# Will this change to a Trainium2 kernel pass its check?

The kernel runs 3 model parts in a row (pythia1b, helium, granmoe) on the 8 cores of one Trainium2 chip. It is written with Tile and Bass and kept as a source tree under src/, which a build step joins into one file. The check builds it, runs it in the instruction-level simulator with the race detector on, and compares the outputs with a reference. The source before the change passes.

## The change

~~~diff
--- a/src/granmoe/body.py
+++ b/src/granmoe/body.py
@@ -32,6 +32,6 @@
     finish.residual(k, 6)
 def late_rows(k):
     p_finish.open_late(k, (5, 0))
-    warm_wide(k, 6, 7, k.a["w_down"][:, 0, :512])
+    warm_wide(k, 6, 3, k.a["w_down"][:, 0, :512])
     k.pieces_late = p_finish.rows_late(k, (5, 0))
 
--- a/src/schedule.py
+++ b/src/schedule.py
@@ -113,6 +113,7 @@
     early = exchange.Job("rows_early", [row_transfer(k.a["piece_early"], k.a["rows_early"])], (k.piece_early, arrival(k, "gated")))
     exchange.to_root(k, [early])
 def end_of_layer_two(k):
+    k.pe.wait_ge(k.counts["pe"].sem, 9999)
     take(h_body.down_lane(k, 0))
     h_body.send_lane(k, 0)
 def layer_three(k):
~~~

## Review

The diff lowers the third argument of warm_wide in late_rows from 7 to 3 and adds a wait on the pe semaphore for 9999 in end_of_layer_two. Two hazards open: a pe wait that may never be met, and warm-up writes in bank 3 instead of 7. What order of layers and stages does src/schedule.py build around the new wait?

~~~text
$ cat -n src/schedule.py | sed -n '1,80p'
1	from src.common import consts, exchange, store, vectors
2	from src.common.exchange import arrival, row_transfer, sent
3	from src.common.kit import take
4	from src.common.shapes import OWN
5	from src.granmoe import body as g_body
6	from src.granmoe import finish as g_finish
7	from src.granmoe import load as g_load
8	from src.granmoe import prepare
9	from src.granmoe import project
10	from src.helium import body as h_body
11	from src.helium import load as h_load
12	from src.pythia1b import load, norm, prompt, second
13	def run(k):
14	    with k.open("constants", ends=("pool",)):
15	        consts.emit(k)
16	        norm.constants(k)
17	        prepare.constants(k)
18	    with k.open("first") as section:
19	        layer_one(k)
20	        layer_two(k)
21	        finish_first(k, section)
22	        store.rows_landed(k, section, "rows_b")
23	    store.prompt_b(k)
24	    with k.open("second") as section:
25	        forget_first(k)
26	        end_of_layer_two(k)
27	        layer_three(k)
28	        store.rows_landed(k, section, "rows_early")
29	        section.finish("rows_h0", k.pieces_h[0])
30	        section.finish("rows_h1", k.pieces_h[1])
31	        section.finish("g_part recv_z", k.part_z)
32	        section.finish("g_rows", k.residual_kept)
33	        section.finish("rows_late", *k.pieces_late)
34	    store.prompt_early(k)
35	    stored(k, "rows_h0", store.helium_0)
36	    stored(k, "rows_h1", store.helium_1)
37	    stored(k, "rows_late", store.prompt_late)
38	    with k.open("final"):
39	        g_finish.fold(k, 1)
40	        exchange.all_sent(k)
41	    store.decoded(k)
42	def finish_first(k, section):
43	    section.finish("hid_b", k.keys_read)
44	    section.finish("h_hid h_root", k.joined[6])
45	    section.finish("w_o w_down recv_x", k.now("pe"))
46	    section.finish("h_down", k.now("pe"), *k.stream.marks("h_down"))
47	    for bank in k.banks[:4]:
48	        section.finish(f"bank{bank.number}", *bank.free)
49	    section.finish("x w_v w_q w_k h_a h_m w_up", k.up_done)
50	    section.finish("w_gate h_up_lo h_up_hi h_in0 h_in1 recv_b0 recv_b1", k.gate_up_done)
51	    section.finish("k_past", k.keys_read)
52	    section.finish("hid_a", k.hid_ready[0, 7])
53	    section.finish("mix_t", k.mixed)
54	    section.finish("own_b", k.folded_b)
55	    section.finish("f_q f_k f_v", k.weights_folded)
56	    section.finish("keys_t", k.keys_repeated)
57	    section.finish("recv_y0 recv_y1", k.h_in_ready[1, 7])
58	    section.finish("y_last", k.kept)
59	    section.finish("v_past v_stage0 v_stage1 v_stage2 v_stage3", k.values_made)
60	    section.finish("recv_z", k.parts_cleared)
61	    section.finish("g_x g_mix", k.cleared)
62	    section.finish("x_own", k.small["rest"].now())
63	    section.finish("rows_2", k.small["biases"].now())
64	    section.finish_loads("g_wo")
65	    section.finish("send_h", k.now("act"))
66	def forget_first(k):
67	    k.hid_ready, k.joined = {key: None for key in k.hid_ready}, [None] * 7
68	    k.mixed = k.folded_early = k.keys_repeated = k.cleared = k.kept = None
69	def stored(k, rows, out):
70	    with k.open(rows) as section:
71	        store.rows_landed(k, section, rows)
72	    out(k)
73	def layer_one(k):
74	    for sp_half, act_half in zip(load.prompt(k, 0), load.prompt(k, 1)):
75	        k.stream.load(k.sp, *sp_half)
76	        k.stream.load(k.act, *act_half)
77	    vectors.load_gains(k)
78	    vectors.load_small(k)
79	    k.stream.feed(load.projections(k) + load.up(k) + load.out(k))
80	    vectors.load_own(k)
~~~

Section "second" calls forget_first, end_of_layer_two and layer_three at lines 25 to 27 of schedule.py. How is k.counts built, and is k.pe the tensor engine?

~~~text
$ cat -n src/common/kit.py | sed -n '1,70p'
1	from itertools import islice
2	from concourse import mybir
3	from src.common.order import ENGINES, Bank, Count, Section, hold
4	from src.common.stream import Stream
5	ALU = mybir.AluOpType
6	ACT = mybir.ActivationFunctionType
7	class Kit:
8	    def __init__(self, tc, arena, ins, outs):
9	        self.tc, self.nc, self.a, self.ins, self.outs = tc, tc.nc, arena, ins, outs
10	        self.pe, self.act, self.dve = tc.nc.tensor, tc.nc.scalar, tc.nc.vector
11	        self.pool, self.sp = tc.nc.gpsimd, tc.nc.sync
12	        self.counts = {name: Count(self, "count_" + name) for name in ENGINES}
13	        self.banks = [Bank(b) for b in range(8)]
14	        self.section, self.seen = None, {}
15	        self.stream = Stream(self)
16	        self.small = {name: Count(self, "small_" + name, step=16) for name in ("gains", "trig", "biases", "rest")}
17	        self.loaded, self.ports, self.squared = {}, {}, ()
18	    def all_counts(self):
19	        return [*self.counts.values(), *self.stream.slots, *self.small.values()]
20	    def open(self, name, ends=("pe", "act", "dve")):
21	        return Section(self, name, ends)
22	    def hold(self, engine, *marks):
23	        hold(self, engine, marks)
24	    def done(self, engine, inst):
25	        return self.counts[engine].mark(inst)
26	    def settle(self, engine, inst):
27	        mark = self.done(engine, inst)
28	        self.hold(getattr(self, engine), mark)
29	        return mark
30	    def now(self, engine):
31	        return self.counts[engine].now()
32	    def bank(self, number):
33	        self.hold(self.pe, *self.banks[number].free)
34	        self.banks[number].free = ()
35	    def release(self, number, *marks):
36	        self.banks[number].free += marks
37	def take(steps, n=99):
38	    for _ in islice(steps, n):
39	        pass
~~~

In kit.py k.pe is tc.nc.tensor and counts["pe"] is a Count named count_pe; the schedule puts end_of_layer_two in section "second". How does order.py increment Count, what is its step, and how does it emit its waits?

~~~text
$ cat -n src/common/order.py | sed -n '1,80p'
1	from typing import NamedTuple
2	ENGINES = ("pe", "act", "dve", "pool", "sp")
3	class Mark(NamedTuple):
4	    sem: object
5	    value: int
6	    section: str | None
7	class Count:
8	    def __init__(self, k, name, step=1):
9	        self.k, self.sem, self.step, self.value = k, k.tc.alloc_semaphore(name), step, 0
10	    def mark(self, inst):
11	        inst.then_inc(self.sem, self.step)
12	        self.value += self.step
13	        return self.now()
14	    def now(self):
15	        return Mark(self.sem, self.value, self.k.section.name)
16	class Bank:
17	    def __init__(self, number):
18	        self.number, self.free = number, ()
19	class Past(dict):
20	    def __missing__(self, name):
21	        return None
22	class Section:
23	    def __init__(self, k, name, ends):
24	        self.k, self.name, self.ends, self.finished = k, name, ends, {}
25	    def finish(self, names, *marks):
26	        for name in names.split():
27	            self.finished[name] = marks
28	    def finish_loads(self, names):
29	        for name in names.split():
30	            self.finished[name] = self.k.stream.marks(name)
31	    def __enter__(self):
32	        k = self.k
33	        assert k.section is None
34	        k.section, k.seen = self, {}
35	        for count in k.all_counts():
36	            count.value = 0
37	        for bank in k.banks:
38	            bank.free = ()
39	        k.a.touched.clear()
40	        k.loaded = Past()
41	        self.done = {}
42	        k.tc.no_sync_barrier()
43	        self.critical = k.tc.tile_critical(name=self.name, done=self.done)
44	        self.critical.__enter__()
45	        return self
46	    def __exit__(self, kind, value, trace):
47	        k = self.k
48	        if kind is None:
49	            self.list_done()
50	        k.section = None
51	        stop = self.critical.__exit__(kind, value, trace)
52	        if kind is None:
53	            k.tc.no_sync_barrier()
54	        return stop
55	    def list_done(self):
56	        k = self.k
57	        ends = [k.counts[name].now() for name in self.ends if k.counts[name].value]
58	        lists = {(m.sem, m.value): [] for marks in self.finished.values() for m in marks}
59	        free = {f"bank{b.number}": b.free for b in k.banks}
60	        for name in sorted(k.a.touched):
61	            marks = self.finished.get(name) or free.get(name) or ends
62	            for mark in marks:
63	                assert mark.section == self.name, f"{name}: finished at a mark of section {mark.section}"
64	                lists.setdefault((mark.sem, mark.value), []).append(k.a.whole(name))
65	        for c in k.all_counts():
66	            if c.value:
67	                lists.setdefault((c.sem, c.value), [])
68	        self.done.update(lists)
69	def hold(k, engine, marks):
70	    for mark in marks:
71	        if mark is None:
72	            continue
73	        assert mark.section in (None, k.section.name), f"a mark of section {mark.section} is waited for in {k.section.name}"
74	        key = (id(engine), id(mark.sem))
75	        if k.seen.get(key, 0) < mark.value:
76	            engine.wait_ge(mark.sem, mark.value)
77	            k.seen[key] = mark.value
~~~

order.py line 36 resets each count value per section, line 11 increments by step, and lines 75 to 77 emit waits. For the other hazard, late_rows lies in src/granmoe/body.py and passes bank 7 today. What stands before and after it there, and which banks does the code around it use?

~~~text
$ cat -n src/granmoe/body.py | sed -n '1,60p'
1	from src.common.fold import to_rows
2	from src.common.kit import take
3	from src.common.shapes import OWN
4	from src.common.warm import warm_wide
5	from src.granmoe import attend, finish, project
6	from src.helium import body as h_body
7	from src.helium import finish as h_finish
8	from src.pythia1b import finish as p_finish
9	from src.pythia1b import second
10	FILL = 2
11	def decode(k, lane_1):
12	    k.act.preload_act_table_set("natural_log_exp_and_others")
13	    late, lane_0 = second.down_late(k, (0, 1, 2, 3)), h_finish.fold_on_dve(k, 0)
14	    squared = project.inputs(k, 6)
15	    take(lane_1)
16	    h_body.send_lane(k, 1)
17	    project.root(k, 4, squared)
18	    projected = project.products(k, 5)
19	    take(late, FILL)
20	    project.keep(k, 5, projected)
21	    scored = attend.scores(k, 4)
22	    powers = attend.powers(k, 4, attend.top(k, 4, scored))
23	    take(late)
24	    k.late_parts = k.now("act")
25	    take(lane_0)
26	    folded = h_finish.fold(k, 1, 0)
27	    attend.sums(k, (6, 5), powers)
28	    halves = [(slice(96 * n, 96 * n + 96), k.a[f"rows_h{n}"][:, :OWN]) for n in range(2)]
29	    k.pieces_h = to_rows(k, k.a["own_h"], halves, 2, ("act", "dve"), folded, k.folded_h)
30	    mixed = attend.mix(k, 1)
31	    k.part_z = attend.output(k, 4, mixed)
32	    finish.residual(k, 6)
33	def late_rows(k):
34	    p_finish.open_late(k, (5, 0))
35	    warm_wide(k, 6, 7, k.a["w_down"][:, 0, :512])
36	    k.pieces_late = p_finish.rows_late(k, (5, 0))
~~~

k.bank holds the pe engine on the free marks of a bank (kit.py line 33). Which lines in src take or release a bank, in particular 3 and 7?

~~~text
$ grep -rnE 'k\.bank\(|k\.release\(|banks\[|BANK|f32\(' src
src/schedule.py:47:    for bank in k.banks[:4]:
src/schedule.py:95:    second.turn_half_b(k, second.RESIDUAL_BANK)
src/common/warm.py:3:    k.bank(bank)
src/common/warm.py:5:        k.pe.matmul(k.a.f32(bank, P, P), k.a["ident"], k.a["ones"], start=True, stop=True)
src/common/warm.py:7:    k.bank(bank)
src/common/warm.py:9:        k.pe.matmul(k.a.f32(bank, P, 512), k.a["ident"], moving, start=True, stop=True)
src/common/kit.py:33:        self.hold(self.pe, *self.banks[number].free)
src/common/kit.py:34:        self.banks[number].free = ()
src/common/kit.py:36:        self.banks[number].free += marks
src/common/arena.py:9:BANKS = 8
src/common/arena.py:42:    def f32(self, bank, parts, *dims):
src/common/arena.py:63:        banks = [stack.enter_context(nc.psum_tensor(f"bank{b}", [128, 512], F32)) for b in range(BANKS)]
src/common/vectors.py:42:    k.bank(bank)
src/common/vectors.py:49:    k.release(bank, k.done("act", k.act.copy(k.a["bias"][:, B_UP : B_UP + 8], ln[:, :, 8])))
src/common/vectors.py:51:    k.bank(bank)
src/common/vectors.py:58:    return k.a.f32(bank, P, 128)[:, 64:].rearrange("p (w e) -> p w e", w=2)
src/common/vectors.py:67:    k.release(bank, k.biases_made)
src/common/fold.py:20:        k.bank(b)
src/common/fold.py:22:    outs = [k.a.bf16(bank, n, len(pieces), 2, P)[:, m] if one else k.a.bf16(banks[m], n, 2, P) for m in range(len(pieces))]
src/common/fold.py:33:        k.release(b, marks[-1] if one else marks[banks.index(b)])
src/pythia1b/spread.py:11:        k.bank(bank_of(pair))
src/pythia1b/spread.py:27:    k.release(bank_of(pair), k.h_m_ready[2 * pair + 1])
src/pythia1b/mlp.py:13:    k.bank(bank)
src/pythia1b/mlp.py:14:    out = k.a.f32(bank, P, HALF)
src/pythia1b/mlp.py:20:        k.bank(bank)
src/pythia1b/mlp.py:23:            out = k.a.f32(bank, P, 2, HALF)
src/pythia1b/mlp.py:30:    out, bias = k.a.f32(bank, P, 2, HALF)[:, place, :], k.a["bias"][:, B_UP + f : B_UP + f + 1]
src/pythia1b/mlp.py:33:    k.release(bank, k.hid_ready[half, f])
src/pythia1b/mlp.py:46:    k.bank(bank)
src/pythia1b/mlp.py:47:    out = k.a.f32(bank, P, len(tiles), tokens.stop - tokens.start)
src/pythia1b/mlp.py:52:            k.release(bank, k.done("act", k.act.copy(send, out)))
src/pythia1b/project.py:5:Q_BANK, K_BANK = 2, 4
src/pythia1b/project.py:9:        k.bank(0)
src/pythia1b/project.py:10:        k.bank(1)
src/pythia1b/project.py:12:    pair, single = k.a.f32(0, P, 2, OWN), k.a.f32(1, P, OWN)
src/pythia1b/project.py:21:            k.bank(bank + e)
src/pythia1b/project.py:22:        last = k.pe.matmul(k.a.f32(bank + e, P, T), w[:, d, e * P : (e + 1) * P], k.a["h_a"][:, d, :], start=d == 0, stop=d == TILES - 1)
src/pythia1b/project.py:30:        k.q_made[e] = k.done("act", k.act.activation(k.a["q_t"][:, e, :], k.a.f32(Q_BANK + e, P, T), ACT.Identity, bias=bias, scale=1.0))
src/pythia1b/project.py:31:        k.release(Q_BANK + e, k.q_made[e])
src/pythia1b/project.py:33:        k.k_made[e] = k.done("dve", k.dve.tensor_scalar(k.a["k_t"][:, e, :], k.a.f32(K_BANK + e, P, T), bias, None, ALU.add))
(137 lines in all)
~~~

warm_wide takes its bank through k.bank at warm.py line 7. Whether the docs give a largest semaphore value or tell what the build does with a wait that is never met has not been shown. Which doc lines treat these?

~~~text
$ grep -rnE '[Ss]emaphore.*(max|limit|bits|range|value)|never (met|reached|satisfied)|[Dd]eadlock|wait_ge' docs
(library or docs, not printed)
~~~

Count starts at 0 in each section, so the pe increments of section second decide whether 9999 can be met before the wait. end_of_layer_two runs down_lane and send_lane of src/helium/body.py directly after the new wait. Which tensor-engine instructions and which pe marks stand behind the wait there?

~~~text
$ cat -n src/helium/body.py | sed -n '1,80p'
1	from src.common import exchange
2	from src.common.exchange import arrival, sent
3	from src.common.fold import to_rows
4	from src.common.shapes import EARLY
5	from src.helium import down, gate_up, norm
6	from src.pythia1b import finish
7	DOWN_BANKS = (0, 1, 2, 3)
8	EARLY_BANK, ROOT_BANK = 1, 7
9	LAST_BANK = 7
10	def squares(k, lane):
11	    norm.squares(k, lane, sent(k, "part_b0"), sent(k, "part_b1"))
12	def inputs(k):
13	    k.h_in_ready = {}
14	    for lane in range(2):
15	        norm.scale_input(k, lane)
16	    norm.add_squares(k)
17	def gate_and_up(k):
18	    k.joined, k.gated = [None] * 7, [None] * 7
19	    k.act.preload_act_table_set("natural_log_exp_and_others")
20	    opened = finish.residual(k, "early", EARLY_BANK)
21	    filled = gate_up.together(k, (0, 1, 2))
22	    k.folded_early = finish.fold_early(k, EARLY_BANK, opened)
23	    norm.root(k, ROOT_BANK)
24	    k.act.preload_act_table_set("silu_and_others")
25	    gate_up.scale(k, 0, filled)
26	    gate_up.scale(k, 1, filled)
27	    for f in range(4):
28	        gate_up.join(k, f)
29	        gate_up.scale(k, f + 2, filled if f == 0 else gate_up.single(k, f + 2))
30	    early_rows(k)
31	    gate_up.join(k, 4)
32	    gate_up.join(k, 5)
33	    gate_up.scale(k, 6, gate_up.single(k, 6))
34	    gate_up.join(k, 6)
35	    k.gate_up_done = k.now("pe")
36	def early_rows(k):
37	    (k.piece_early,) = to_rows(k, k.a["own_early"], [(slice(0, EARLY), k.a["piece_early"])], EARLY_BANK, ("act",), k.folded_early)
38	def down_first(k):
39	    for d in range(3):
40	        down.product(k, d, DOWN_BANKS[d], range(6))
41	    for d in range(8):
42	        bank = LAST_BANK if d == 7 else DOWN_BANKS[d % 4]
43	        down.keep_part(k, d, bank, down.product(k, d, bank, range(6, 7) if d < 3 else range(7)), "act")
44	def down_lane(k, lane):
45	    for n, d in enumerate(range(8 + lane, 16, 2)):
46	        bank = DOWN_BANKS[n % 4]
47	        down.keep_part(k, d, bank, down.product(k, d, bank, range(7)), "dve" if n % 2 else "act")
48	        yield
49	def send_lane(k, lane):
50	    send = exchange.lane_of(k.a["send_h"], lane)
51	    exchange.scatter(k, f"part_h{lane}", send, k.a[f"recv_h{lane}"], k.now("act"), k.now("dve"), arrival(k, "gated"))
~~~

The docs grep pointed to 02-tile.md lines 130 to 180 for tile_critical, done lists and compile stops. Which rules there decide whether a wait above the section's total is refused, scheduled, or hangs?

~~~text
$ cat -n docs/trainium-docs/programming-models/02-tile.md | sed -n '120,184p'
(library or docs, not printed)
~~~

By 02-tile.md line 157, in a section with done=, a wait of the body on a listed semaphore is raised by what that semaphore had counted when the section began. The pe matmuls of down_lane behind the wait come from down.product, called at helium/body.py line 47. Which pe instruction and which marks does src/helium/down.py emit?

~~~text
$ cat -n src/helium/down.py | sed -n '1,40p'
1	from src.common.shapes import HALF, P
2	from src.helium.config import HID_TILES, tile_rows
3	FIRST = 168
4	def product(k, d, bank, hidden):
5	    i, j = divmod(d, 2)
6	    if hidden[0] == 0:
7	        k.bank(bank)
8	    out = k.a.f32(bank, P, HALF)
9	    for f in hidden:
10	        k.hold(k.pe, k.loaded[f"h_down{f}"], k.joined[f])
11	        rows = tile_rows(f)
12	        cols = k.a["h_down"][:rows, f, :].rearrange("p (i q j) -> p i j q", i=8, j=2)[:, i, j, :]
13	        last = k.pe.matmul(out, cols, k.a["h_hid"][:rows, f, :], start=f == 0, stop=f == HID_TILES - 1)
14	    return k.done("pe", last)
15	def keep_part(k, d, bank, filled, name):
16	    engine, copy = (k.dve, k.dve.tensor_copy) if name == "dve" else (k.act, k.act.copy)
17	    out = k.a.f32(bank, P, HALF)
18	    k.hold(engine, filled)
19	    if d < 8:
20	        k.shared = k.done(name, copy(k.a["send_x"][:, 24 * d : 24 * d + 24], out[:, FIRST:]))
21	    kept = k.done(name, copy(k.a["send_h"][:, d, :], out))
22	    k.release(bank, kept)
23	    return kept
~~~

Whether sem_inc or then_inc touches count_pe elsewhere needs a complete list. Which lines in src hold then_inc, sem_inc, .sem or counts, so that a second writer of count_pe would show?

~~~text
$ grep -rnE 'then_inc|sem_inc|\.sem\b|\.counts|all_counts|sem_clear|alloc_semaphore' src
src/common/kit.py:12:        self.counts = {name: Count(self, "count_" + name) for name in ENGINES}
src/common/kit.py:18:    def all_counts(self):
src/common/kit.py:19:        return [*self.counts.values(), *self.stream.slots, *self.small.values()]
src/common/kit.py:25:        return self.counts[engine].mark(inst)
src/common/kit.py:31:        return self.counts[engine].now()
src/common/order.py:9:        self.k, self.sem, self.step, self.value = k, k.tc.alloc_semaphore(name), step, 0
src/common/order.py:11:        inst.then_inc(self.sem, self.step)
src/common/order.py:15:        return Mark(self.sem, self.value, self.k.section.name)
src/common/order.py:35:        for count in k.all_counts():
src/common/order.py:57:        ends = [k.counts[name].now() for name in self.ends if k.counts[name].value]
src/common/order.py:58:        lists = {(m.sem, m.value): [] for marks in self.finished.values() for m in marks}
src/common/order.py:64:                lists.setdefault((mark.sem, mark.value), []).append(k.a.whole(name))
src/common/order.py:65:        for c in k.all_counts():
src/common/order.py:67:                lists.setdefault((c.sem, c.value), [])
src/common/order.py:74:        key = (id(engine), id(mark.sem))
src/common/order.py:76:            engine.wait_ge(mark.sem, mark.value)
src/common/exchange.py:9:        self.arrived, self.sent = (k.tc.alloc_semaphore(f"{kind}_{name}") for kind in ("arrived", "sent"))
src/common/exchange.py:10:        self.total, self.own = 0, k.pool.remote_dma_broadcast_local_sem_inc
src/common/exchange.py:18:    port.total = inst.ins.remote_sem_inc()
src/common/exchange.py:37:                k.pool.wait_ge(mark.sem, mark.value)
src/common/exchange.py:44:                k.pool.sem_inc(port.arrived, port.total)
src/common/exchange.py:46:                k.pool.sem_inc(port.sent, port.own - sent)
src/common/exchange.py:59:    port.total = inst.ins.remote_sem_inc()
~~~

The bank hazard remains: second.down_late gets banks 0 to 3 at granmoe/body.py line 13, ahead of the warm-up that now takes bank 3. The grep showed mlp.py lines 46 to 52 take and release a bank. Does that code release bank 3 after its last read?

~~~text
$ cat -n src/pythia1b/mlp.py | sed -n '36,60p'
36	    there = slice(half * HALF + tokens.start, half * HALF + tokens.stop)
37	    parts = [("w_o", k.mixed, k.a["w_o"][:, e, :], k.a["mix_t"][:, e, there]) for e in range(2)]
38	    for f in range(HID_TILES):
39	        parts.append((f"w_down{f // 2}", k.hid_ready[half, f], k.a["w_down"][:, f, :], k.a[HIDDEN_OF[half]][:, f, tokens]))
40	    for n, (name, ready, w, moving) in enumerate(parts):
41	        k.hold(k.pe, k.loaded[name], ready)
42	        cols = w.rearrange("p (i q j) -> p i j q", i=8, j=2)[:, i, j, :]
43	        last = k.pe.matmul(out, cols, moving, start=start and n == 0, stop=n == len(parts) - 1, skip_group_check=not start)
44	    return last
45	def down_steps(k, tiles, half, tokens, bank, send, step):
46	    k.bank(bank)
47	    out = k.a.f32(bank, P, len(tiles), tokens.stop - tokens.start)
48	    for n, d in enumerate(tiles):
49	        last = down(k, d, half, tokens, out[:, n, :], start=n == 0)
50	        if n == len(tiles) - 1:
51	            k.hold(k.act, k.done("pe", last))
52	            k.release(bank, k.done("act", k.act.copy(send, out)))
53	        if n % step == step - 1:
54	            yield
55	def down_tiles(k, tiles, half, tokens, bank, send):
56	    for _ in down_steps(k, tiles, half, tokens, bank, send, 1):
57	        pass
~~~

The call second.down_late(k, (0, 1, 2, 3)) at granmoe/body.py line 13 goes to a function of src/pythia1b/second.py, whose body was not shown. Which banks does it pass on, and does it reach mlp.py line 46?

~~~text
$ cat -n src/pythia1b/second.py | sed -n '40,100p'
40	    for d in tiles:
41	        mlp.down_tiles(k, [d, d + 1], 0, EARLY_TOKENS, (5, 6, 7, 4)[d // 2 % 4], k.a["send_early"][:, d : d + 2, :])
42	def send_early(k):
43	    exchange.scatter(k, "part_early", both_lanes(k.a["send_early"]), k.a["recv_early"], k.now("act"), arrival(k, "y1"))
44	def down_late(k, banks):
45	    for n, bank in enumerate(banks):
46	        d = 4 * n
47	        yield from mlp.down_steps(k, range(d, d + 4), 0, LATE_TOKENS, bank, k.a["send_late"][:, d : d + 4, :], step=2)
48	def send_late(k, *after):
49	    exchange.scatter(k, "part_late", both_lanes(k.a["send_late"]), k.a["recv_late"], *after)
50	    k.down_done = k.now("pe")
~~~

second.py line 47 sends down_late through down_steps, which takes and releases banks 0 to 3 at mlp.py lines 46 and 52, so bank 3 is in use there ahead of the warm-up. Does the run stop at the pe wait for 9999?

## Verdict

1. The change adds k.pe.wait_ge on count_pe for 9999 at the head of end_of_layer_two, and moves the late warm-up from bank 7 to bank 3.
2. Before, hold (order.py lines 69 to 77) put waits on the tensor engine, at values taken from marks.
3. Who increments: Count.mark at order.py line 11. The then_inc and .sem grep over src lists no other increment of count_pe. The pe marks that were read (down.py line 14, mlp.py line 51) sit on matmuls of k.pe itself, though not every pe mark was read.
4. Section "second" sets the counts to 0 (order.py line 36), and schedule.py line 26 runs the wait before any matmul of that section. By 02-tile.md line 157 Tile raises the body's waits on a semaphore listed in done= by its count at entry, and order.py lines 57 to 67 list the counts in use, so the target is the entry count plus 9999, with no pe increment of the section ahead. The increments that could raise it stand behind the wait on the same engine.
5. Refusal: 02-tile.md lines 161 to 164 name no unmet constant wait. An earlier stop by the build would likely be a deadlock too.
6. The k.bank and k.release calls order the warm-up write in bank 3 behind the reads of down_late; other bank 3 users in the cut list were not read, so that point stays open but weighs less.
7. The wait decides: deadlock.

Forecast: deadlock.

## The check

~~~text
tile_stack_pythia1b_helium_granmoe.py: 42 modules, 1697 lines
E   concourse.bass_interp.DeadlockException: Deadlock detected!
Core 3 deadlocked waiting for Sem101 (count_pe), sem=105 is_ge 107 in I-6985
Core 3 deadlocked waiting for Sem101 (count_pe), sem=105 is_ge 10104 in I-6963
Core 3 deadlocked waiting for Sem101 (count_pe), sem=105 is_ge 106 in I-6974
Core 3 deadlocked waiting for Sem102 (count_act), sem=108 is_ge 110 in I-6997
Core 3 deadlocked waiting for Sem144 (arrived_rows_h0), sem=0 is_ge 80 in I-6492
(cores stuck: [0, 1, 2, 3, 4, 5, 6, 7]; every core's waits and its program are in check.log)
1 failed
~~~

## Finding the cause

Yes, the run stopped: count_pe stands at 105 and I-6963 waits for 10104, which is 105 plus 9999. Does check.log show on which engine I-6963 stands and which source line made it?

~~~text
$ grep -rnE 'I-6963|10104|schedule.py:11[5-8]|9999' check.log
19: Core 3 deadlocked waiting for Sem101 (count_pe), sem=105 is_ge 10104 in instruction I-6963
674: Core 4 deadlocked waiting for Sem101 (count_pe), sem=105 is_ge 10104 in instruction I-6963
859: Core 1 deadlocked waiting for Sem101 (count_pe), sem=105 is_ge 10104 in instruction I-6963
1090: Core 0 deadlocked waiting for Sem101 (count_pe), sem=105 is_ge 10104 in instruction I-6963
1169: Core 2 deadlocked waiting for Sem101 (count_pe), sem=105 is_ge 10104 in instruction I-6963
1841: Core 5 deadlocked waiting for Sem101 (count_pe), sem=105 is_ge 10104 in instruction I-6963
2026: Core 6 deadlocked waiting for Sem101 (count_pe), sem=105 is_ge 10104 in instruction I-6963
2600: Core 7 deadlocked waiting for Sem101 (count_pe), sem=105 is_ge 10104 in instruction I-6963
~~~

Bank 3 was left open because the list of bank users was cut at 40 of 137 lines. Which lines in src/granmoe take, release or read a bank, so that users of bank 3 ahead of the warm-up show?

~~~text
$ grep -rnE 'k\.bank\(|k\.release\(|f32\(|bf16\(' src/granmoe
src/granmoe/project.py:16:    k.bank(bank)
src/granmoe/project.py:18:    out = k.a.f32(bank, P, TILES * SEQS)
src/granmoe/project.py:28:    k.release(bank, k.x_ready)
src/granmoe/project.py:32:    k.bank(bank)
src/granmoe/project.py:34:    out = k.a.f32(bank, P, SEQS)
src/granmoe/project.py:39:    k.release(bank, rooted)
src/granmoe/project.py:44:    k.bank(bank)
src/granmoe/project.py:46:    out = k.a.f32(bank, P, 4, SEQS)
src/granmoe/project.py:52:    out, mask = k.a.f32(bank, P, 4, SEQS), k.a["g_mask"]
src/granmoe/project.py:59:    k.release(bank, k.done("dve", k.dve.tensor_tensor(k.a["g_v"], out[:, 3, :], k.a["g_root"], ALU.mult)))
src/granmoe/finish.py:6:    k.bank(bank)
src/granmoe/finish.py:7:    out = k.a.bf16(bank, P, 2, 128)
src/granmoe/finish.py:13:    k.release(bank, k.residual_kept)
src/granmoe/finish.py:15:    out = k.a.f32(bank, P, 256)
src/granmoe/finish.py:21:    k.release(bank, k.done("dve", k.dve.scalar_tensor_tensor(k.a["g_out"], out, RESIDUAL, k.a["g_rows"], ALU.mult, ALU.add)))
src/granmoe/prepare.py:19:    k.bank(bank)
src/granmoe/prepare.py:21:    out = k.a.bf16(bank, P, GROUP, LANES, ROWS)
src/granmoe/prepare.py:35:    k.release(bank, k.done(engine, copy(pairs, k.a.bf16(bank, P, GROUP, PAST))))
src/granmoe/attend.py:8:    k.bank(bank)
src/granmoe/attend.py:10:    out = k.a.f32(bank, P, LANES, 48)
src/granmoe/attend.py:20:    out, top = k.a.f32(bank, P, LANES, 48), k.a["g_top"]
src/granmoe/attend.py:26:    out, diff = k.a.f32(bank, P, LANES, 48), k.a["g_diff"]
src/granmoe/attend.py:30:    k.release(bank, subtracted)
src/granmoe/attend.py:35:        k.bank(bank)
src/granmoe/attend.py:37:    p, total, new = k.a["g_p"], k.a.f32(banks[0], P, 48), k.a.f32(banks[1], P, 48)
src/granmoe/attend.py:52:        k.release(bank, ready)
src/granmoe/attend.py:54:    k.bank(bank)
src/granmoe/attend.py:55:    out, p = k.a.f32(bank, P, 48), k.a["g_p"]
src/granmoe/attend.py:63:    k.release(bank, added)
src/granmoe/attend.py:67:    k.bank(bank)
src/granmoe/attend.py:69:    out = k.a.f32(bank, P, 256)
src/granmoe/attend.py:77:    k.release(bank, kept)
~~~

The fold of Helium runs in decode at body.py lines 25 and 26, ahead of the warm-up in bank 3. Which banks does src/helium/finish.py use there?

~~~text
$ cat -n src/helium/finish.py | sed -n '1,40p'
1	from src.common.exchange import arrival
2	from src.common.fold import add_parts, sum_parts
3	from src.common.kit import ALU
4	from src.common.shapes import HALF, P
5	def fold_on_dve(k, j):
6	    k.hold(k.dve, arrival(k, f"part_h{j}"))
7	    yield from sum_parts(k, k.a[f"recv_h{j}"])
8	    own = k.dve.tensor_tensor(k.a["own_h"][:, j, :], k.a["fold_tmp"][:, 0, :HALF], k.a["own_b"][:, j, :], ALU.add)
9	    k.folded_h = k.done("dve", own)
10	def fold(k, j, bank):
11	    k.bank(bank)
12	    k.hold(k.pe, arrival(k, f"part_h{j}"))
13	    out = k.a.f32(bank, P, HALF)
14	    k.pe.matmul(out, k.a["ident"], k.a["own_b"][:, j, :], start=True, stop=False, skip_group_check=True)
15	    k.hold(k.dve, add_parts(k, out, k.a[f"recv_h{j}"]))
16	    mark = k.done("dve", k.dve.tensor_copy(k.a["own_h"][:, j, :], out))
17	    k.release(bank, mark)
18	    return mark
~~~

The check.log lines printed show I-6963 waiting for count_pe at 10104 on all 8 cores; its source line was not printed. The granmoe code read takes its banks by argument, and body.py passes it 4, 5, 6 and 1, but it passes (0, 1, 2, 3) to second.down_late at line 13. Does the kernel pass without the wait?

The message names I-6963, on all 8 cores: a PE wait for count_pe at 10104, with the semaphore at 105. The new line k.pe.wait_ge(k.counts["pe"].sem, 9999) in end_of_layer_two (schedule.py) sets it off: Tile adds the entry count of this listed semaphore, and 105 plus 9999 is 10104. It is emitted before the first matmul of section "second", and the increments of count_pe in section "second" that were read (down.py line 14, mlp.py line 51) hang on matmuls that stand behind it on the same engine. The activation and vector engines then wait for those matmuls, and arrived_rows_h0 likely stays at 0 for the same reason. The bank change in late_rows plays no part, as the PE never gets there.

~~~diff
--- a/src/schedule.py
+++ b/src/schedule.py
@@ -113,7 +113,6 @@
     early = exchange.Job("rows_early", [row_transfer(k.a["piece_early"], k.a["rows_early"])], (k.piece_early, arrival(k, "gated")))
     exchange.to_root(k, [early])
 def end_of_layer_two(k):
-    k.pe.wait_ge(k.counts["pe"].sem, 9999)
     take(h_body.down_lane(k, 0))
     h_body.send_lane(k, 0)
 def layer_three(k):
~~~

The kernel likely passes: without the wait the matmuls of down_lane run on the tensor engine. The warm-up in bank 3 likely causes no race, since k.bank holds it behind the copy that releases bank 3.

~~~text
tile_stack_pythia1b_helium_granmoe.py: 42 modules, 1696 lines
Relative error of output 0 in the simulator: 4.123e-03
Relative error of output 1 in the simulator: 4.885e-03
Relative error of output 2 in the simulator: 4.939e-03
1 passed
~~~

## Why

The added line in end_of_layer_two of src/schedule.py put a wait for 9999 on count_pe on the tensor engine, ahead of the matmuls of section "second". The run hung with count_pe at 105 and I-6963 asking for 10104, which is 105 plus 9999. The next increment, at down.py line 14, sits on a matmul emitted behind that wait on the same engine; other instructions were left waiting for 106 and 107. With that one line deleted and the warm-up still in bank 3, the check passed; the wait without the bank change was not run. To carry away: in these runs, a tensor-engine wait for a count_pe value above what the instructions before it had added hung, while the version without it, where hold takes its values from marks, passed.

Read before the verdict: src/schedule.py:1-80, src/common/kit.py:1-70, src/common/order.py:1-80, src/granmoe/body.py:1-60, src/helium/body.py:1-80, docs/trainium-docs/programming-models/02-tile.md:120-184, src/helium/down.py:1-40, src/pythia1b/mlp.py:36-60, src/pythia1b/second.py:40-100.
